# Will this change to a Trainium2 kernel pass its check?

The kernel runs 3 model parts in a row (sdxl, openelm, qwen317) on the 8 cores of one Trainium2 chip. It is written with Tile and Bass and kept as a source tree under src/, which a build step joins into one file. The check builds it, runs it in the instruction-level simulator with the race detector on, and compares the outputs with a reference. The source before the change passes.

## The change

~~~diff
--- a/src/common/exchange.py
+++ b/src/common/exchange.py
@@ -51,7 +51,17 @@
     def _announce(self, name, inc, flight, local_inc, srcs, dst, critical=True):
         flight.inc += local_inc
         flight.srcs += srcs
-        arrival = self.cc.wait_inc(self.sems[name], inc, acquire=[dst])
+        if name == "s_op_all:1":
+            self.pending = (name, inc, flight, dst, critical)
+            return
+        self.arrive(name, inc, flight, dst, critical)
+    def arrive(self, name, inc, flight, dst, critical):
+        if name in ("s_op_all:1", "s_h3T_all11", "s_part_all1:1", "o_kvT_all", "o_h2T_all0", "o_part_all0", "q_hT_all"):
+            for _ in range(7):
+                self.cc.wait_inc(self.sems[name], inc // 8, block_collective=True)
+            arrival = self.cc.wait_inc(self.sems[name], inc // 8, acquire=[dst], block_collective=True)
+        else:
+            arrival = self.cc.wait_inc(self.sems[name], inc, acquire=[dst])
         if critical:
             self.arrivals.append((flight, arrival))
     def gather(self, name, src, pattern, dst=None, critical=True, fresh=False):
--- a/src/schedule.py
+++ b/src/schedule.py
@@ -61,6 +61,7 @@
     x1 = oproj.begin(k)
     ckv.project(k)
     ckv.share(k)
+    k.exchange.arrive(*k.exchange.pending)
     issued = k.nc.gpsimd.memset(k.tile("mark")[:], 0.0)
     k.exchange.settle(1)
     warm(k, 8)
~~~

## Review

The diff splits the wait out of _announce into arrive, and for seven names replaces one wait_inc by eight waits of inc // 8 with block_collective. This read of src/common/exchange.py asks what inc, flight, srcs and cc are, and who uses arrivals afterwards.

~~~text
$ cat -n src/common/exchange.py | sed -n '1,80p'
1	from concourse import mybir
2	from concourse.replica_groups import get_cc_xor_peer_info
3	from src.common.core import CORES
4	GROUPS = [list(range(CORES))]
5	PIECES = {"s_kv_peer": 2, "s_op_all": 2, "s_part_all1": 2, "s_part_all0": 2, "q_part_all": 2, "q_y_all": 2}
6	CHAINS = [
7	    ["s_op_all", "s_part_all1", "o_h2T_all0", "q_hT_all"], ["s_op_all:1", "s_part_all1:1"],
8	    ["s_h3T_all10", "o_kvT_all", "o_part_all0", "q_part_all"], ["s_h3T_all11", "q_part_all:1"],
9	]
10	class Flight:
11	    def __init__(self, sem):
12	        self.sem, self.inc, self.srcs, self.sent = sem, 0, [], None
13	class Exchange:
14	    def __init__(self, k):
15	        self.k, self.block, self.cc, self.sems, self.flying, self.count, self.arrivals = k, None, None, {}, [], 0, []
16	    def open(self, more=(), flights=3):
17	        uses = self.k.arena.uses.values()
18	        names = [f"{u.name}:{n}" if n else u.name for u in uses for n in range(PIECES.get(u.name, 1))] + [*more]
19	        slot = {name: chain[0] for chain in CHAINS for name in chain}
20	        slots = list(dict.fromkeys(slot.get(name, name) for name in names))
21	        tiles = [self.k.tile(n) for n in dict.fromkeys([*(u.buffer for u in uses), *more])]
22	        self.block = self.k.tc.collective(replica_groups=GROUPS, shared_outs=[t[:] for t in tiles], sems=len(slots) + flights)
23	        self.cc = self.block.__enter__()
24	        sems = dict(zip(slots, self.cc.sems))
25	        self.sems, self.ring = {name: sems[slot.get(name, name)] for name in names}, list(self.cc.sems[len(slots) :])
26	    def flight(self, fresh):
27	        if fresh or not self.flying:
28	            new = Flight(self.ring[self.count % len(self.ring)])
29	            assert all(old.sem is not new.sem for old in self.flying), "too many flights at once"
30	            self.flying.append(new)
31	            self.count += 1
32	        return self.flying[-1]
33	    def settle(self, count=None):
34	        now, self.flying = (self.flying, []) if count is None else (self.flying[:count], self.flying[count:])
35	        for flight in now:
36	            for src in flight.srcs:
37	                name = next(n for n, t in self.k.tiles.items() if t.tensor.name == src.tensor.name)
38	                assert self.k.arena.regions[name].last >= self.k.arena.now, f"{name} is gone, its packets may not be"
39	            flight.sent = self.cc.wait_inc(flight.sem, flight.inc, acquire_for_writing=flight.srcs, block_collective=True)
40	    def gates(self, early=False):
41	        waits, self.arrivals = self.arrivals, []
42	        sent = list({id(w): w for w in (flight.sent or arrival for flight, arrival in waits)}.values())
43	        return sent, sent if early else [arrival for _, arrival in waits]
44	    def close(self):
45	        self.settle()
46	        self.block.__exit__(None, None, None)
47	    def _broadcast(self, name, src, dst, critical, fresh, **form):
48	        dst, flight = self.k.tile(name)[:] if dst is None else dst, self.flight(fresh)
49	        inc = self.cc.remote_dma_broadcast_einops(dst, src, remote_sem=self.sems[name], local_sem=flight.sem, **form)
50	        self._announce(name, inc, flight, self.k.nc.gpsimd.remote_dma_broadcast_local_sem_inc, [src], dst, critical)
51	    def _announce(self, name, inc, flight, local_inc, srcs, dst, critical=True):
52	        flight.inc += local_inc
53	        flight.srcs += srcs
54	        arrival = self.cc.wait_inc(self.sems[name], inc, acquire=[dst])
55	        if critical:
56	            self.arrivals.append((flight, arrival))
57	    def gather(self, name, src, pattern, dst=None, critical=True, fresh=False):
58	        self._broadcast(name, src, dst, critical, fresh, repeat=pattern)
59	    def scatter(self, name, src, pattern, dst=None, critical=True, fresh=False):
60	        self._broadcast(name, src, dst, critical, fresh, rearrange=pattern)
61	    def swap(self, pieces):
62	        flight = self.flight(False)
63	        for arm in self.k.tc.SwitchCoreId([mybir.EngineType.Pool], n=128):
64	            peer = get_cc_xor_peer_info(arm.logical, 1)
65	            engines = bin(peer.peer_dma_mask).count("1")
66	            for name, _, _, ends in pieces:
67	                dst, src = ends(arm.logical % CORES)
68	                self.cc.remote_dma(dst, src, remote_sem=self.sems[name], local_sem=flight.sem, pid=peer.peer_pid, routing_id=peer.peer_routing_id, dma_engine_mask=peer.peer_dma_mask)
69	        for name, dst, srcs, _ in pieces:
70	            self._announce(name, engines, flight, engines, srcs, dst, False)
71	    def to_first(self, name, src=None, rows=None):
72	        dst, sem = self.k.tile(name.split(":")[0])[rows or slice(0, src.shape[0])], self.sems[name]
73	        src, own = dst[:, 0, :] if src is None else src, src is None
74	        for arm in self.k.tc.SwitchCoreId([mybir.EngineType.Pool], n=128):
75	            rank = arm.logical % CORES
76	            if rank:
77	                peer = get_cc_xor_peer_info(arm.logical, rank)
78	                self.cc.remote_dma(dst[:, rank, :], src, remote_sem=sem, pid=peer.peer_pid, routing_id=peer.peer_routing_id, dma_engine_mask=peer.peer_dma_mask)
79	            else:
80	                peers = [get_cc_xor_peer_info(arm.logical + r, r) for r in range(1, CORES)]
~~~

The lines showed inc coming from remote_dma_broadcast_einops at line 49 and one wait_inc for the full inc at line 54; CHAINS lets several names share one semaphore. The arrive hunk now waits in eighths. Where does lib/concourse define wait_inc and block_collective?

~~~text
$ grep -rnE 'def wait_inc|block_collective|def remote_dma_broadcast_einops|acquire_for_writing' lib/concourse
(library or docs, not printed)
~~~

The grep pointed to lib/concourse/tile.py, wait_inc at line 727. This read asks what a blocking wait does on Pool and what tile.py says of partial counts.

~~~text
$ cat -n lib/concourse/tile.py | sed -n '727,806p'
(library or docs, not printed)
~~~

Lines 746-773 showed that a blocking wait executes on Pool, holds the later sends of the same collective, and deadlocks if a held send belongs to the awaited set; they did not explain partial counts. Does to_first (line 71) announce too?

~~~text
$ cat -n src/common/exchange.py | sed -n '80,130p'
80	                peers = [get_cc_xor_peer_info(arm.logical + r, r) for r in range(1, CORES)]
81	                if not own:
82	                    self.k.nc.gpsimd.tensor_copy(dst[:, 0, :], src)
83	                self.cc.wait_inc(sem, sum(bin(p.peer_dma_mask).count("1") for p in peers), acquire=[dst])
~~~

The file ends at line 83; the seven names of the arrive hunk need their senders. Where in src do s_op_all, s_h3T_all11, s_part_all1, o_kvT_all, o_h2T_all0, o_part_all0 and q_hT_all appear, and where are settle and gates called?

~~~text
$ grep -rnE 's_op_all|s_h3T_all|s_part_all|o_kvT_all|o_h2T_all|o_part_all|q_hT_all|exchange\.(settle|gates|gather|scatter|swap|to_first|open|close)' src
src/sdxl/selfattn.py:47:    name, src = ("s_op_all", "s_op_all:1")[par], k.tile(f"s_op{par}")[:].rearrange("p j c -> p (j c)")
src/sdxl/selfattn.py:48:    k.exchange.scatter(name, src, "R (S q) c -> S (R q) c", dst=k.tile("s_op_all")[:, par, :])
src/sdxl/selfattn.py:70:    k.exchange.settle()
src/sdxl/ckv.py:19:    k.exchange.gather("s_ckv_all", own[:].rearrange("p t c -> p (t c)"), "R p c -> S p R c", dst=k.tile("s_ckv_all")[:].rearrange("p r t c -> p r (t c)"), critical=False, fresh=True)
src/sdxl/plan.py:94:    use("s_op_all", "x_a", [2, 1280], "start", "s_oproj"),
src/sdxl/plan.py:96:    *[use(f"s_h3T_all1{half}", ("x_d", "x_e")[half], [8, 160], "s_oproj", "s_ffn1") for half in range(2)],
src/sdxl/plan.py:97:    use("s_h3T_all0", "x_c", [8, 320], "s_oproj", "o_wo"),
src/sdxl/plan.py:98:    use("s_part_all1", "x_a", [2, 1280], "s_cq", "s_red1"),
src/sdxl/plan.py:99:    use("s_part_all0", "x_b", [2, 1280], "s_co", "q_in"),
src/sdxl/ffn.py:19:        k.exchange.gather(f"s_h3T_all{name}", own[:].rearrange("p k n -> p (k n)"), "R p c -> S p R c", critical=par == 1, fresh=par == 0)
src/sdxl/ffn.py:20:    k.exchange.settle()
src/sdxl/ffn.py:22:    hT = k.tile("s_h3T_all0" if half is None else f"s_h3T_all1{half}")
src/sdxl/ffn.py:35:    names = ["s_h3T_all10", "s_h3T_all11", "s_hid1", *(f"s_w{n}{j}" for n in ("gate", "up", "down") for j in range(2))]
src/sdxl/ffn.py:41:    k.exchange.settle()
src/sdxl/ffn.py:43:    name = (f"s_part_all{par}", f"s_part_all{par}:1")[half]
src/sdxl/ffn.py:44:    dst, src = k.tile(f"s_part_all{par}")[:, half, :], k.tile(f"s_part{par}{half}")[:].rearrange("p j c -> p (j c)")
src/sdxl/ffn.py:45:    k.exchange.scatter(name, src, "R (S q) c -> S (R q) c", dst=dst, critical=par == 1, fresh=half == 0)
src/sdxl/ffn.py:56:    got, y, begun = k.tile(f"s_part_all{par}"), k.tile(f"s_y{par}"), ps is not None
src/sdxl/ffn.py:67:    k.exchange.to_first(f"s_y_all{par}", k.tile(f"s_y{par}")[:])
src/sdxl/qkv.py:17:    k.exchange.swap([(("s_kv_peer", "s_kv_peer:1")[n], dst, [src], lambda rank: (dst, src)), *more])
src/sdxl/oproj.py:15:    nc, got, sums, x1 = k.nc, k.tile("s_op_all"), k.tile("s_sum_rows"), k.tile("s_x1")
src/qwen317/inputs.py:44:    k.exchange.gather("q_hT_all", hT[:].rearrange("p n q -> p (n q)"), "R p c -> S p R c")
src/qwen317/plan.py:22:    use("q_hT_all", "x_c", [8, 256], "o_ffn0", "q_ffn"),
src/qwen317/ffn.py:10:    hT, hid = k.tile("q_hT_all"), k.tile("q_hid")
src/qwen317/ffn.py:15:    pipeline.gates(k, "mm", [k.whole("q_hT_all"), *tiles("gate")], first, TURNS)
src/qwen317/ffn.py:21:    pipeline.ups(k, "mm", [k.whole("q_hT_all"), hid, *tiles("up"), *downs[0]], first, TURNS, [parts[0][:2]], parts[0][2])
src/qwen317/ffn.py:31:    k.exchange.scatter(("q_part_all", "q_part_all:1")[n], src, "R (S q) c -> S (R q) c", dst=dst)
src/qwen317/ffn.py:43:    k.exchange.to_first(("q_y_all", "q_y_all:1")[n], rows=rows)
src/schedule.py:33:    k.stream.gate([[*gate, *filter(None, [behind])] for gate in k.exchange.gates(early)])
src/schedule.py:41:    k.exchange.open(more=["s_xown"])
src/schedule.py:65:    k.exchange.settle(1)
src/schedule.py:69:    k.exchange.settle()
src/schedule.py:113:    k.nc.gpsimd.tensor_copy(k.tile("mark")[0:1], k.tile("o_h2T_all0")[0:1, 0, 0:1])
src/schedule.py:119:    k.exchange.settle(1)
src/schedule.py:121:    k.exchange.settle()
src/schedule.py:122:    k.stream.gate(k.exchange.gates(early=True))
src/schedule.py:133:    k.exchange.settle()
src/schedule.py:134:    k.stream.gate(k.exchange.gates(early=True))
src/schedule.py:142:    q_ffn.run(k, lambda: k.exchange.to_first("o_y_all0", k.tile("o_y0")[:]))
src/schedule.py:147:    k.exchange.to_first("o_y_all1", k.tile("o_y1")[:])
(58 lines in all)
~~~

Line 83 showed to_first waits on its own; the grep placed settle and gates calls in src/schedule.py, and s_op_all:1 sent at selfattn.py:48. How do sends, settle, gates and the deferred arrive interleave in schedule.py around lines 30 to 90?

~~~text
$ cat -n src/schedule.py | sed -n '26,105p'
26	    "o_wq0", "o_wq1", "o_wkv", "o_wo0", "o_wo1", "o_wo2", "o_wgate0", "o_wgate1", "o_wup0", "o_wup1", "o_wdown0",
27	    *[f"q_wgate{j}" for j in range(6)], *[f"q_wup{j}" for j in range(6)], *[f"q_wdown{n}{m}" for n in range(2) for m in range(6)],
28	]
29	def at(k, stage):
30	    k.arena.now = AT[stage]
31	    k.stream.pump()
32	def resume(k, stage, early=False, behind=None):
33	    k.stream.gate([[*gate, *filter(None, [behind])] for gate in k.exchange.gates(early)])
34	    at(k, stage)
35	def sdxl(k):
36	    load.columns(k)
37	    load.x_tiles(k)
38	    consts.early(k, cfg.EPS)
39	    qkv.prepare(k)
40	    load.pad(k)
41	    k.exchange.open(more=["s_xown"])
42	    consts.moves(k)
43	    k.stream.pump(until="s_wckv")
44	    k.stream.small("vectors", vectors.load(k) + o_load.head_gains(k))
45	    k.find_index("s")
46	    k.nc.gpsimd.tensor_copy(k.tile("s_cols32")[:], k.tile("s_cols")[:])
47	    k.arena.set_banks(tr=(0, 1, 6, 7), warm=(5,))
48	    at(k, "s_ln1")
49	    warm(k, 20)
50	    ln1.run(k)
51	    consts.sums(k)
52	    k.find_index("p")
53	    k.later = load.own_half_rows(k) + o_load.rope_inputs(k) + o_load.mask_inputs(k) + o_load.gains(k)
54	    at(k, "s_qkv")
55	    k.arena.set_banks(tr=(0, 1), mm=(2, 3, 4, 5), acc=(6, 7), stat=(7,), row=(2, 3, 4, 5), wide_row=(2, 4), warm=(6,))
56	    qkv.run(k)
57	    k.stream.gate([[k.nc.gpsimd.memset(k.tile("mark")[:], 0.0)]])
58	    at(k, "s_attn")
59	    selfattn.attend(k)
60	    k.arena.now = AT["s_ckv"]
61	    x1 = oproj.begin(k)
62	    ckv.project(k)
63	    ckv.share(k)
64	    issued = k.nc.gpsimd.memset(k.tile("mark")[:], 0.0)
65	    k.exchange.settle(1)
66	    warm(k, 8)
67	    resume(k, "s_oproj", behind=issued)
68	    oproj.self_out(k, x1)
69	    k.exchange.settle()
70	    at(k, "s_cq")
71	    crossattn.queries(k)
72	    at(k, "s_cattn")
73	    crossattn.attend(k)
74	    at(k, "s_co")
75	    oproj.cross_out(k)
76	    at(k, "s_ln3")
77	    ffn.norm_and_gather(k)
78	    resume(k, "s_ffn1")
79	    k.arena.set_banks(tr=(0, 1), mm=(4, 5, 2, 3), wide=(6,), stat=(7,), warm=(7,))
80	    ffn.keep(k, 0, ffn.begin(k, 0, "mm", more=False))
81	    y1 = ffn.begin(k, 1, "wide")
82	    for which in ("vectors", "vectors3"):
83	        vectors.turn(k, which)
84	    o_load.rope(k)
85	    o_load.mask(k)
86	    q_inputs.place(k)
87	    o_load.pad(k)
88	    k.find_index("a")
89	    warm(k, 6)
90	    ffn.critical(k, "mm")
91	    resume(k, "s_red1")
92	    k.arena.set_banks(tr=(0, 1), mm=(2, 3, 6), bg=(4, 5), wide=(6, 3), acc=(7,), stat=(7,), warm=(7,))
93	    k.filler.add(ffn.background(k, 0, "bg"))
94	    k.filler.take(5)
95	    warm(k, 2)
96	    ffn.reduce(k, 1, y1)
97	    ffn.send_out(k, 1)
98	def openelm(k):
99	    at(k, "o_in")
100	    k.nc.gpsimd.memset(k.tile("o_V")[:, :, :, 64:65], 1.0)
101	    o_inputs.run(k)
102	    at(k, "o_qkv")
103	    o_qkv.run(k)
104	    at(k, "o_kv")
105	    o_qkv.share_kv(k)
~~~

Line 61 runs oproj.begin before the deferred arrive, and both s_op_all sends precede it; open stays whether begin reads s_op_all. The eighths raise the other question: what do the docs say of waits that count less than all increments of a remote semaphore?

~~~text
$ grep -rnE '[Ss]emaphore race|partial count|part of the (increments|arrivals|count)|fewer than|intermediate (count|value)|different increments' docs
(library or docs, not printed)
~~~

Whether oproj.begin reads s_op_all before the deferred arrive is open from the schedule lines 61 to 64, and oproj.py:15 takes that tile as got. Which function of src/sdxl/oproj.py holds line 15, and does begin read the tile?

~~~text
$ cat -n src/sdxl/oproj.py | sed -n '1,50p'
1	from src.common.core import P
2	from src.common.norms import layer_norm_pair
3	from src.common.order import warm
4	from src.common.rows import affine, halves, project, strides, turned
5	from src.common.vectors import column, turn
6	from src.sdxl import config as cfg
7	def row_banks(k):
8	    return [k.bank("row", [P, 320])[:] for _ in range(2)]
9	def begin(k):
10	    outs, x = row_banks(k), k.tile("s_xown")
11	    own = lambda n, j: x[0:64, j * cfg.SPLIT : (j + 1) * cfg.SPLIT]
12	    project(k, outs, [0], lambda n: k.tile("regroup")[0:64, :], own, cfg.SPLIT, bias="sdxl_b_o", more="first")
13	    return outs
14	def self_out(k, outs):
15	    nc, got, sums, x1 = k.nc, k.tile("s_op_all"), k.tile("s_sum_rows"), k.tile("s_x1")
16	    for par in range(2):
17	        for c, out in enumerate(outs):
18	            for j in range(2):
19	                cols = slice(j * cfg.SPLIT + c * 320, j * cfg.SPLIT + (c + 1) * 320)
20	                nc.tensor.matmul(out[64 * j : 64 * j + 64, :], sums[:, par, :], got[:, par, cols], start=False, stop=par == 1)
21	    h2, h2T = k.tile("s_h2"), k.tile("s_h2T")
22	    layer_norm_pair(k, halves(h2), outs, cfg.EPS, "s_ln2", lambda: (turn(k, "vectors5"), warm(k, 1)), lambda: warm(k, 6), True)
23	    for out, ps in zip(halves(x1), outs):
24	        nc.scalar.copy(out, ps)
25	    view, tmp = (lambda t: t[:].rearrange("p m (j i) -> p m j i", j=2)), k.tile("s_ln2_t")
26	    wide = lambda column: column.rearrange("p (m j) -> p m j", j=2).unsqueeze(3).to_broadcast([P, 5, 2, 64])
27	    gain, bias = (wide(column(k, f"sdxl_{n}_c", "vectors5")) for n in "gb")
28	    for lo, hi in ((0, 2), (2, 5)):
29	        ps, part = turned(k, strides(h2, 5)[lo:hi]), slice(lo, hi)
30	        affine(k, view(h2T)[:, part], view(ps), gain[:, part], bias[:, part], view(tmp)[:, part])
31	def square(k, name, j, m):
32	    part = int(m > 1)
33	    return k.tile(f"s_w{name}{j}{part}")[:, m - 2 * part, :]
34	def cross_out(k):
35	    mT, outs = k.tile("s_mixcT"), row_banks(k)
36	    weight = lambda n, j: square(k, "co", *n)[:, j * cfg.SPLIT : (j + 1) * cfg.SPLIT]
37	    project(k, outs, ORDER, lambda n: mT[:, n[1], 64 * n[0] : 64 * n[0] + 64], weight, cfg.SPLIT, bias="sdxl_b_co")
38	    for out, ps, x in zip(halves(k.tile("s_x2")), outs, halves(k.tile("s_x1"))):
39	        k.nc.vector.tensor_add(out, ps, x)
40	ORDER = [(j, m) for m in range(5) for j in range(2)]
~~~

oproj.begin (lines 9-13) reads s_xown, regroup and a bias but not s_op_all, which self_out reads after the arrive, closing that hazard; one page, 05-dma-engines.md line 152, says of a DMA's completion semaphore that a count short of the full 16 leaves open which bytes have landed. How does lib describe the simulator's check of waits on remote counts?

~~~text
$ grep -rnE '[Ss]emaphore race|SemaphoreRace|semaphore_race|(several|multiple|different|unordered|concurrent) (increments|incrementers|updates|senders|peers)|def remote_wait_inc' lib/concourse
(library or docs, not printed)
~~~

The grep pointed to SemaphoreRace in lib/concourse/race_detector.pyi at line 42 and to remote_wait_inc in bass_core_rust.pyi at line 350. Does the detector's stub say when a wait on a count that several senders raise is a race?

~~~text
$ cat -n lib/concourse/race_detector.pyi | sed -n '1,80p'
(library or docs, not printed)
~~~

The stub defines SemaphoreRace without its condition, so the eighths stay open. The earlier grep also pointed to remote_wait_inc in lib/concourse/bass_core_rust.pyi at line 350. Does its documentation limit waits on part of a set, and say what inc a broadcast returns?

~~~text
$ cat -n lib/concourse/bass_core_rust.pyi | sed -n '284,363p'
(library or docs, not printed)
~~~

Lines 350-360 of bass_core_rust.pyi give the signature alone: neither partial waits nor the inc of a broadcast. The open hazard is a blocking wait for inc // 8 that arrivals of any of eight cores might meet. Which lines in docs state what the detector or wait_inc requires of such counts?

~~~text
$ grep -rnE 'SemaphoreRace|race[ _-]detector|wait_inc|semaphore.{0,80}\b(race|racy|ambiguous)|\b(race|racy|ambiguous).{0,80}semaphore' docs
(library or docs, not printed)
~~~

The grep of docs gave rules for tracing a wait_inc after the core's own sends and for semaphore waits, but none of the shown lines states the detector's rule for partial counts. That hazard stays open and weighs most. Does the check report a semaphore race on the waits for inc // 8?

## Verdict

1. The change delays the arrival of s_op_all:1 until after ckv.share, and for seven names replaces one wait for inc by eight executed Pool waits for inc // 8, of which the last acquires dst.
2. Before, exchange.py:54 announced the full inc without a blocking wait; tile.py:741-746 says that such a marker executes nothing and readers wait for the arrivals.
3. Early read of s_op_all: closed for oproj.begin, whose lines 9-13 read s_xown and regroup; self_out reads the tile at oproj.py:15-20, after the arrive at schedule.py:64 of the changed file. ckv.project was not opened, so it is likely but not shown to be harmless.
4. Deadlock: tile.py:771-773 names a held send of the awaited set. In _broadcast the send is traced at line 49 before the announcement at line 50, and ckv.share precedes the delayed wait. Dependencies of later peers were not followed to the end, so a cycle is unlikely but open.
5. Lost remainder: whether inc divides by eight was not shown; open.
6. Partial counts weigh most. GROUPS (line 4) holds all cores, and the broadcast raises one remote_sem. A first wait for an eighth can likely be met by the increments of any sender, in no fixed order, whereas the full count needed the whole set. The detector's rule was not found, so this is open, but SemaphoreRace exists in race_detector.pyi:42. The likely outcome is a semaphore race.

Forecast: semaphore race.

## The check

~~~text
tile_stack_sdxl_openelm_qwen317.py: 37 modules, 1787 lines
E   concourse.bass_interp.WorkerRaceCondition: Worker process crashed during simulation: 6 (exit code 1)
E   Worker 6 raised bass_rust.SemaphoreRace: Pool (I-1192) waits for semaphore $119 collective_3_88 >= 2, which can be met by core 5 (I-1156) (incremented it to 2) and also by core 4 (I-1156) (incremented it to 4): on hardware the wait may pass after either.
1 failed
~~~

## Finding the cause

The check confirmed a semaphore race: Pool waits for collective_3_88 >= 2, which core 5 (raising it to 2) or core 4 (raising it to 4) can meet. Does check.log show the source line of I-1192 and of I-1156, so that the wait and its sends can be tied to one name?

~~~text
$ grep -rnE 'I-1192|I-1156|collective_3_88|exchange\.py|schedule\.py|src/' check.log
30:bass_rust.SemaphoreRace: Pool (I-1192) waits for semaphore $119 collective_3_88 >= 2, which can be met by core 5 (I-1156) (incremented it to 2) and also by core 4 (I-1156) (incremented it to 4): on hardware the wait may pass after either.
45:E   Worker 6 raised bass_rust.SemaphoreRace: Pool (I-1192) waits for semaphore $119 collective_3_88 >= 2, which can be met by core 5 (I-1156) (incremented it to 2) and also by core 4 (I-1156) (incremented it to 4): on hardware the wait may pass after either.
~~~

Pending the source lines behind I-1192, the changed source decides which waits run: arrive has a branch of seven names and pending is set in _announce. Which lines of src name arrive, pending and block_collective now?

~~~text
$ grep -rnE 'arrive\(|pending|block_collective|inc // 8' src
src/schedule.py:64:    k.exchange.arrive(*k.exchange.pending)
src/common/exchange.py:39:            flight.sent = self.cc.wait_inc(flight.sem, flight.inc, acquire_for_writing=flight.srcs, block_collective=True)
src/common/exchange.py:55:            self.pending = (name, inc, flight, dst, critical)
src/common/exchange.py:57:        self.arrive(name, inc, flight, dst, critical)
src/common/exchange.py:58:    def arrive(self, name, inc, flight, dst, critical):
src/common/exchange.py:61:                self.cc.wait_inc(self.sems[name], inc // 8, block_collective=True)
src/common/exchange.py:62:            arrival = self.cc.wait_inc(self.sems[name], inc // 8, acquire=[dst], block_collective=True)
~~~

check.log gives no source line for I-1192; src shows that the eighths stand at exchange.py:61-62 and the deferred arrive at schedule.py:64. The deferral must stay valid with one full wait. What do selfattn.py lines 40-75 do between the s_op_all sends and the settle at line 70?

~~~text
$ cat -n src/sdxl/selfattn.py | sed -n '40,90p'
40	        k.nc.tensor.transpose(ps[:, kt, :], mix[:, par, at : at + P], k.ident[:])
41	    k.nc.vector.tensor_copy(k.tile(f"s_mixT{par}")[:], ps[:])
42	def products(k, par, cs):
43	    mT, op, w = k.tile(f"s_mixT{par}"), k.tile(f"s_op{par}"), k.tile("s_wo")
44	    rhs = lambda c, kt: w[:, kt, cs[c] * 320 : (cs[c] + 1) * 320]
45	    pipeline.products(k, "mm", [mT, w], op, [op[:, c, :] for c in cs], lambda kt: mT[:, kt, :], rhs, 3, 320)
46	def send(k, par):
47	    name, src = ("s_op_all", "s_op_all:1")[par], k.tile(f"s_op{par}")[:].rearrange("p j c -> p (j c)")
48	    k.exchange.scatter(name, src, "R (S q) c -> S (R q) c", dst=k.tile("s_op_all")[:, par, :])
49	def attend(k):
50	    for load in k.later:
51	        load()
52	    outs = [k.bank("acc", [P, 5, 65]) for _ in range(2)]
53	    scores(k, 0)
54	    scores(k, 1)
55	    warm(k, 6)
56	    for n in range(len(PAIRS)):
57	        turn(k, 2 * n)
58	        turn(k, 2 * n + 1)
59	        if n + 2 < len(PAIRS):
60	            scores(k, n + 2)
61	        if n:
62	            mix(k, 2 * n - 2, outs)
63	            mix(k, 2 * n - 1, outs)
64	        if n - 1 in LAST:
65	            finish(k, LAST[n - 1], outs)
66	    lines(k, 0)
67	    mix(k, 8, outs)
68	    mix(k, 9, outs)
69	    finish(k, 1, outs)
70	    k.exchange.settle()
71	    products(k, 0, (0, 1))
72	    lines(k, 1)
73	    products(k, 0, (2, 3))
74	    send(k, 0)
75	    products(k, 1, (0, 1))
76	    products(k, 1, (2, 3))
77	    send(k, 1)
~~~

The s_op_all:1 send is the last line of attend; oproj.begin, ckv.project and ckv.share run between it and its delayed arrival. Do lines 1-30 of src/sdxl/ckv.py read s_op_all or hold a send that a full blocking wait could delay?

~~~text
$ cat -n src/sdxl/ckv.py | sed -n '1,40p'
1	from src.common.core import BF16, P
2	from src.common.linear import chain
3	from src.sdxl import config as cfg
4	def prepare(k):
5	    mem, memT = k.tile("s_mem"), k.tile("s_memT")
6	    for quad in range(4):
7	        ps = k.bank("tr", [P, 4, P], BF16)
8	        for n in range(4):
9	            kt = 4 * quad + n
10	            k.nc.tensor.transpose(ps[:, n, :], mem[:, kt : kt + 16 * (P - 1) + 1 : 16], k.ident[:])
11	        k.copy("av"[quad % 2], memT[:, 4 * quad : 4 * quad + 4, :], ps[:])
12	def project(k):
13	    nc, memT, w = k.nc, k.tile("s_memT"), k.tile("s_wckv")
14	    ps = k.bank("stat", [P, 2, cfg.CK])
15	    chain(nc, ps[:], ((memT[:, kt, :], w[:, :, kt, :]) for kt in range(cfg.SRC_KT)))
16	    nc.vector.tensor_copy(k.tile("s_ckv")[:], ps[:])
17	def share(k):
18	    own = k.tile("s_ckv")
19	    k.exchange.gather("s_ckv_all", own[:].rearrange("p t c -> p (t c)"), "R p c -> S p R c", dst=k.tile("s_ckv_all")[:].rearrange("p r t c -> p r (t c)"), critical=False, fresh=True)
20	def values(k):
21	    nc, V, flat = k.nc, k.tile("s_Vc"), k.tile("s_cv")
22	    nc.vector.tensor_copy(flat[:].rearrange("p (r c) -> p r c", r=8), k.tile("s_ckv_all")[:, :, 1, :])
23	    nc.vector.tensor_copy(V[:, :, 0:64], flat[:].rearrange("p (h e) -> p h e", e=64))
24	def flatten(k):
25	    k.nc.gpsimd.memset(k.tile("s_Vc")[:, :, 64:65], 1.0)
26	    k.nc.scalar.copy(k.tile("s_ck")[:].rearrange("p (r c) -> p r c", r=8), k.tile("s_ckv_all")[:, :, 0, :])
27	    values(k)
28	def turn(k, half):
29	    ps, lo = k.bank("tr", [P, 5, P], BF16), 5 * half
30	    for t in range(5):
31	        k.nc.tensor.transpose(ps[:, t, :], k.tile("s_ck")[:, (lo + t) * P : (lo + t + 1) * P], k.ident[:])
32	    k.nc.scalar.copy(k.tile("s_kcT")[:, lo : lo + 5, :], ps[:])
~~~

How do lines 47-70 of src/common/exchange.py read now, after the change?

~~~text
$ cat -n src/common/exchange.py | sed -n '47,70p'
47	    def _broadcast(self, name, src, dst, critical, fresh, **form):
48	        dst, flight = self.k.tile(name)[:] if dst is None else dst, self.flight(fresh)
49	        inc = self.cc.remote_dma_broadcast_einops(dst, src, remote_sem=self.sems[name], local_sem=flight.sem, **form)
50	        self._announce(name, inc, flight, self.k.nc.gpsimd.remote_dma_broadcast_local_sem_inc, [src], dst, critical)
51	    def _announce(self, name, inc, flight, local_inc, srcs, dst, critical=True):
52	        flight.inc += local_inc
53	        flight.srcs += srcs
54	        if name == "s_op_all:1":
55	            self.pending = (name, inc, flight, dst, critical)
56	            return
57	        self.arrive(name, inc, flight, dst, critical)
58	    def arrive(self, name, inc, flight, dst, critical):
59	        if name in ("s_op_all:1", "s_h3T_all11", "s_part_all1:1", "o_kvT_all", "o_h2T_all0", "o_part_all0", "q_hT_all"):
60	            for _ in range(7):
61	                self.cc.wait_inc(self.sems[name], inc // 8, block_collective=True)
62	            arrival = self.cc.wait_inc(self.sems[name], inc // 8, acquire=[dst], block_collective=True)
63	        else:
64	            arrival = self.cc.wait_inc(self.sems[name], inc, acquire=[dst])
65	        if critical:
66	            self.arrivals.append((flight, arrival))
67	    def gather(self, name, src, pattern, dst=None, critical=True, fresh=False):
68	        self._broadcast(name, src, dst, critical, fresh, repeat=pattern)
69	    def scatter(self, name, src, pattern, dst=None, critical=True, fresh=False):
70	        self._broadcast(name, src, dst, critical, fresh, rearrange=pattern)
~~~

check.log lines 30 and 45 carry the message; the lines before may tell which instruction the worker executed. What does check.log show in lines 1-50 about the traced call behind the wait?

~~~text
$ cat -n check.log | sed -n '1,50p'
1	INFO:   [cond-exclusive-waw] 26 predicated DRAM writes, 0 Sync edges downgraded to NoSync
2	INFO:   [tile-sched] seeded slot tags at schedule_block entry: 222
3	INFO: coresim phase load the stock activation tables: 0.66s wall, 0.36s cpu in this process
4	INFO: coresim shared blob: 0.05GiB/core x 8 cores = 0.37GiB (poisoned at alloc) less 0.15GiB of inputs used in place; top mems: sdxl_w_cq=0.00GiB, sdxl_w_co=0.00GiB, qwen317_w_up=0.00GiB, qwen317_w_gate=0.00GiB, qwen317_w_down=0.00GiB, openelm_w_q=0.00GiB, openelm_w_o=0.00GiB, sdxl_w_up=0.00GiB; the run needs 0.3GiB (extra 0.0GiB), 0.3GiB fits
5	INFO: coresim phase allocate and poison shared mems (78 mems): 0.10s wall, 0.54s cpu in this process
6	INFO: forking 8 workers as a tree
7	Worker: 1, cores: [0]
8	Worker: 2, cores: [1]
9	Worker: 3, cores: [2]
10	Worker: 4, cores: [3]
11	Worker: 5, cores: [4]
12	Worker: 6, cores: [5]
13	Worker: 7, cores: [6]
14	Worker: 8, cores: [7]
15	INFO: coresim phase fork 8 workers: 0.15s wall, 0.13s cpu in this process
16	INFO: coresim phase copy 0.1 GB of inputs into 8 cores (0.2 GB used in place): 0.02s wall, 0.07s cpu in this process
17	Worker 6 failed:
30	bass_rust.SemaphoreRace: Pool (I-1192) waits for semaphore $119 collective_3_88 >= 2, which can be met by core 5 (I-1156) (incremented it to 2) and also by core 4 (I-1156) (incremented it to 4): on hardware the wait may pass after either.
44	E   concourse.bass_interp.WorkerRaceCondition: Worker process crashed during simulation: 6 (exit code 1)
45	E   Worker 6 raised bass_rust.SemaphoreRace: Pool (I-1192) waits for semaphore $119 collective_3_88 >= 2, which can be met by core 5 (I-1156) (incremented it to 2) and also by core 4 (I-1156) (incremented it to 4): on hardware the wait may pass after either.
47	INFO     concourse:_compat.py:1108   [cond-exclusive-waw] 26 predicated DRAM writes, 0 Sync edges downgraded to NoSync
48	INFO     concourse:_compat.py:1108   [tile-sched] seeded slot tags at schedule_block entry: 222
49	INFO     concourse:_compat.py:1108 coresim phase load the stock activation tables: 0.66s wall, 0.36s cpu in this process
50	INFO     concourse:_compat.py:1108 coresim shared blob: 0.05GiB/core x 8 cores = 0.37GiB (poisoned at alloc) less 0.15GiB of inputs used in place; top mems: sdxl_w_cq=0.00GiB, sdxl_w_co=0.00GiB, qwen317_w_up=0.00GiB, qwen317_w_gate=0.00GiB, qwen317_w_down=0.00GiB, openelm_w_q=0.00GiB, openelm_w_o=0.00GiB, sdxl_w_up=0.00GiB; the run needs 0.3GiB (extra 0.0GiB), 0.3GiB fits
~~~

Lines 58-66 of exchange.py show where the eighths and the blocking form stand, and ckv.py shows that share traces its gather before the deferred arrive without reading s_op_all. Does one executed Pool wait for the full inc remove the semaphore race while the deferral and the blocking waits remain?

The message names an executed Pool wait for collective_3_88 >= 2 on worker 6, that is core 5, which the send of core 5 (to 2) or of core 4 (to 4) can meet. exchange.py:60-62 bring it about: for the seven names listed at line 59, arrive splits the total inc of one broadcast into eight waits of inc // 8. The eight cores of GROUPS raise the same semaphore in no fixed order, so a partial count can likely be met by whichever sender comes early; the message shows this for one wait and two cores. The full inc has no such choice, since the whole set must have arrived. The change's loop over range(7) set it off. Which of the seven names owns collective_3_88 is not printed.

~~~diff
--- a/src/common/exchange.py
+++ b/src/common/exchange.py
@@ -57,9 +57,7 @@
         self.arrive(name, inc, flight, dst, critical)
     def arrive(self, name, inc, flight, dst, critical):
         if name in ("s_op_all:1", "s_h3T_all11", "s_part_all1:1", "o_kvT_all", "o_h2T_all0", "o_part_all0", "q_hT_all"):
-            for _ in range(7):
-                self.cc.wait_inc(self.sems[name], inc // 8, block_collective=True)
-            arrival = self.cc.wait_inc(self.sems[name], inc // 8, acquire=[dst], block_collective=True)
+            arrival = self.cc.wait_inc(self.sems[name], inc, acquire=[dst], block_collective=True)
         else:
             arrival = self.cc.wait_inc(self.sems[name], inc, acquire=[dst])
         if critical:
~~~

The build likely succeeds and the check likely passes: each listed arrival becomes one blocking Pool wait for the complete count, which no subset of senders can meet. The deferred s_op_all:1 wait stays after ckv.share and before the settle. The remaining risk is a deadlock from a held send, judged unlikely.

~~~text
tile_stack_sdxl_openelm_qwen317.py: 37 modules, 1785 lines
Relative error of output 0 in the simulator: 5.028e-03
Relative error of output 1 in the simulator: 6.243e-03
Relative error of output 2 in the simulator: 7.351e-03
1 passed
~~~

## Why

In src/common/exchange.py, arrive split the one wait for inc of seven names into eight executed Pool waits for inc // 8. A partial count could be met by more than one sender: the run raised SemaphoreRace on Pool's wait for collective_3_88 >= 2, which core 5, raising it to 2, and core 4, raising it to 4, could meet. With one blocking wait for the full inc instead, and with the deferred arrival of s_op_all:1 and the blocking form kept, the check passed, so the split set off the failure. Which of the seven names owned that wait is not printed. In these runs, splitting a broadcast's inc into eight executed partial waits failed, while one wait for the whole inc held, without block_collective before the change and, for the seven names, with it at last.

Read before the verdict: src/common/exchange.py:1-80, lib/concourse/tile.py:727-806, src/common/exchange.py:80-130, src/schedule.py:26-105, src/sdxl/oproj.py:1-50, lib/concourse/race_detector.pyi:1-80, lib/concourse/bass_core_rust.pyi:284-363.
